# Will this change to a Trainium2 kernel pass its check?

The kernel runs 3 model parts in a row (w2v, aftf, olmo1) on the 8 cores of one Trainium2 chip. It is written with Tile and Bass and kept as a source tree under src/, which a build step joins into one file. The check builds it, runs it in the instruction-level simulator with the race detector on, and compares the outputs with a reference. The source before the change passes.

## The change

~~~diff
--- a/src/aftf/groups.py
+++ b/src/aftf/groups.py
@@ -1,8 +1,11 @@
 from types import SimpleNamespace
 from src.aftf.config import BA, BM, BUP, EPS, GA, GM, MINE
-ENTER = SimpleNamespace(T=MINE, z="zg2", h="x1_s", vec="vec2", gain=GA, bias=BA, bank=0)
-GROUP = SimpleNamespace(
-    T=MINE, mix="mix2_d", w="wo2", x="xC", z="zg2", h="h2_s", scratch="stg2", row=1, vec="vec2", gain=GM, bias=BM, eps=EPS, after="bd2", bank=0,
-    hd="h2_d", wup="wup2", hid="hid2", bup=BUP, wdn="wdn2", ps="p2_s", pd="p2_d", y="y2", all="y2_all",
-)
+ENTER = SimpleNamespace(T=MINE, at=0, z="zg2", h="x1_s", vec="vec2", gain=GA, bias=BA, bank=0)
+PROJECT = SimpleNamespace(T=MINE, mix="mix2_d", w="wo2", x="xC", z="zg2", scratch="stg2", row=1, eps=EPS, after="bd2", bank=0)
+def stripe(h):
+    return SimpleNamespace(
+        T=32, at=32 * h, z="zg2", h=f"h2_s{h}", vec="vec2", gain=GM, bias=BM, bank=2 * h, hd=f"h2_d{h}", wup="wup2", hid=f"hid2_{h}", bup=BUP,
+        wdn="wdn2", ps=f"p2_{h}_s", pd=f"p2_{h}_d", x="xC", y="y2",
+    )
+STRIPES = (stripe(0), stripe(1))
 
--- a/src/aftf/plan.py
+++ b/src/aftf/plan.py
@@ -20,12 +20,12 @@
     "mix2_s": (119 * KB, (128, 8, 64), BF16, 10, 12),
     "mix2_d": (120 * KB, (128, 8, 64), BF16, 10, 12),
     "xC": (110 * KB, (64, 1024), F32, 8, 15),
-    "zg2": (116 * KB, (64, 1024), BF16, 8, 15),
-    "h2_s": (124 * KB + 512, (128, 8, 64), BF16, 12, 14),
-    "h2_d": (127 * KB, (128, 8, 512), BF16, 12, 14),
-    "hid2": (155 * KB, (128, 4, 512), BF16, 14, 14),
-    "p2_s": (165 * KB, (128, 8, 512), BF16, 14, 15),
-    "p2_d": (173 * KB, (128, 8, 512), BF16, 14, 15),
+    "zg2": (205 * KB, (64, 1024), BF16, 8, 15),
+    **{f"h2_s{h}": (124 * KB + 512 + 512 * h, (128, 8, 32), BF16, 12, 14) for h in range(2)},
+    **{f"h2_d{h}": ((127 + 4 * h) * KB, (128, 8, 256), BF16, 10, 14) for h in range(2)},
+    **{f"hid2_{h}": ((155 + 2 * h) * KB, (128, 4, 256), BF16, 14, 14) for h in range(2)},
+    **{f"p2_{h}_s{j}": ((165 + 4 * h + 2 * j) * KB, (128, 8, 128), BF16, 14, 15) for h in range(2) for j in range(2)},
+    **{f"p2_{h}_d{j}": ((173 + 4 * h + 2 * j) * KB, (128, 8, 128), BF16, 10, 15) for h in range(2) for j in range(2)},
     "y2": (193 * KB, (64, 1024), BF16, 15, 17),
     "bo2": (199 * KB, (64, 1024), BF16, 5, 8),
     "bd2": (201 * KB, (64, 1024), BF16, 5, 15),
--- a/src/common/arena.py
+++ b/src/common/arena.py
@@ -1,5 +1,5 @@
 from src.common.types import BF16, F32
-SIZE = 205 * 1024
+SIZE = 207 * 1024
 PAIRS = 4
 def width(shape, dtype):
     n = 4 if dtype == F32 else 2
--- a/src/common/finish.py
+++ b/src/common/finish.py
@@ -2,16 +2,16 @@
 from src.common.types import ALU
 def run(K, p):
     nc, a, T = K.nc, K.A, p.T
-    pd, x, y = a[p.pd], a[p.x], a[p.y]
+    x, y, rows = a[p.x], a[p.y], slice(p.at, p.at + T)
     with section(K, "finish_" + p.y) as s:
         for half in range(2):
             ps, cols = a.bank(p.bank + half), slice(512 * half, 512 * half + 512)
+            pd = a[f"{p.pd}{half}"]
             for j in range(4):
                 for r in range(8):
-                    c = T * (4 * half + j)
-                    mm = nc.tensor.matmul(ps[0:T, 128 * j : 128 * j + 128], lhsT=pd[:, r, c : c + T], rhs=a["ident"][:, :], start=r == 0, stop=r == 7)
+                    mm = nc.tensor.matmul(ps[rows, 128 * j : 128 * j + 128], lhsT=pd[:, r, T * j : T * j + T], rhs=a["ident"][:, :], start=r == 0, stop=r == 7)
             s.dve.wait(s.pe.tick(mm))
-            s.dve.tick(nc.vector.tensor_tensor(out=y[:, cols], in0=x[:, cols], in1=ps[0:T, :], op=ALU.add))
-        s.last(s.pe, pd, a["ident"])
+            s.dve.tick(nc.vector.tensor_tensor(out=y[rows, cols], in0=x[rows, cols], in1=ps[rows, :], op=ALU.add))
+            s.last(s.pe, pd, a["ident"])
         s.last(s.dve, x, y, a.pair[p.bank // 2])
 
--- a/src/common/mlp.py
+++ b/src/common/mlp.py
@@ -24,11 +24,13 @@
                 mm = nc.tensor.matmul(ps, lhsT=w[:, k, 128 * j : 128 * j + 128], rhs=cols, start=k == 0, stop=k == 7)
             s.act.wait(s.pe.tick(mm))
             b, out = a[p.vec][:, p.bup + j : p.bup + j + 1], hid[:, j, r0 * T : r0 * T + nr * T]
+            s.last(s.pe, h, w)
+            s.last(s.act, hid, a[p.vec], a.pair[3])
             banks.give(s.act.tick(nc.scalar.activation(out=out, in_=ps, func=ACTF.Gelu_apprx_tanh, bias=b)))
             yield
 def down(K, s, p, banks, tiles):
     nc, a, T = K.nc, K.A, p.T
-    w, hid, out = a[p.wdn], a[p.hid], a[p.ps]
+    w, hid = a[p.wdn], a[p.hid]
     s.pe.wait(*banks.emptied[-1:])
     for j in tiles:
         for r0, nr in chunks(T):
@@ -37,22 +39,21 @@
                 mm = nc.tensor.matmul(ps, lhsT=w[:, k, 128 * j : 128 * j + 128], rhs=hid[:, k, r0 * T : r0 * T + nr * T], start=k == 0, stop=k == 3)
             e, copy = ((s.dve, nc.vector.tensor_copy), (s.act, nc.scalar.copy))[banks.i % 2]
             e.wait(s.pe.tick(mm))
-            banks.give(e.tick(copy(out[:, r0 : r0 + nr, T * j : T * j + T], ps.rearrange("p (s t) -> p s t", t=T))))
+            out = a[f"{p.ps}{j // 4}"]
+            s.last(s.pe, w, hid)
+            s.last(e, out, a.pair[3])
+            banks.give(e.tick(copy(out[:, r0 : r0 + nr, T * (j % 4) : T * (j % 4) + T], ps.rearrange("p (s t) -> p s t", t=T))))
             yield
 def run(K, p, ups=(), downs=(), beside=None, loads=()):
     a = K.A
     with section(K, f"mlp_{p.hid}_{len(ups)}{len(downs)}") as s:
-        banks, other = Banks(K, s), beside and beside(K, s)
-        for n, steps in ((2, up(K, s, p, banks, ups)), (1, down(K, s, p, banks, downs))):
-            for i, _ in enumerate(steps):
+        banks = Banks(K, s)
+        if beside:
+            beside.into(s)
+        for other, steps in ((None, up(K, s, p, banks, ups)), (beside, down(K, s, p, banks, downs))):
+            for _ in steps:
                 if banks.i == 1:
                     K.stream.put(K, s, loads, (s.pe, 1))
-                for _ in range(n if other else 0):
+                if other:
                     other.step()
-        if other:
-            other.close()
-        s.last(s.pe, *([a[p.hd], a[p.wup]] if ups else []), *([a[p.wdn]] if downs else []), a[p.hid])
-        s.last(s.act, a[p.hid], *([a[p.vec]] if ups else []), a.pair[3], *([a[p.ps]] if downs else []))
-        if downs:
-            s.last(s.dve, a[p.ps], a.pair[3])
 
--- a/src/common/project.py
+++ b/src/common/project.py
@@ -26,8 +26,8 @@
     z, h, vec, ps = a[p.z], a[p.h], a[p.vec], a.half(p.bank + 2)
     with section(K, "columns_" + p.h) as s:
         for k in range(8):
-            x = z[0:T, :].rearrange("p (f k) -> p f k", k=8)[:, :, k]
-            step = nc.tensor.transpose(ps[:, T * k : T * k + T], x, a["ident"][0:T, 0:T])
+            x = z[p.at : p.at + T, :].rearrange("p (f k) -> p f k", k=8)[:, :, k]
+            step = nc.tensor.transpose(ps[:, T * k : T * k + T], x, a["ident"][p.at : p.at + T, p.at : p.at + T])
         s.dve.wait(s.pe.tick(step))
         for k in range(8):
             s1, s2 = vec[:, p.gain + k : p.gain + k + 1], vec[:, p.bias + k : p.bias + k + 1]
--- a/src/common/section.py
+++ b/src/common/section.py
@@ -3,30 +3,31 @@
 def whole(t):
     return t[tuple(slice(None) for _ in t.shape)]
 class Clock:
-    def __init__(self, engine, sem):
-        self.engine, self.sem, self.n, self.seen = engine, sem, 0, {}
+    def __init__(self, section, engine, sem):
+        self.section, self.engine, self.sem, self.n, self.seen = section, engine, sem, 0, {}
     def tick(self, step):
         step.then_inc(self.sem, 1)
         self.n += 1
         return self, self.n
     def wait(self, *marks):
         for clock, n in marks:
-            if self.seen.get(clock, 0) < n:
+            if clock.section is self.section and self.seen.get(clock, 0) < n:
                 self.seen[clock] = n
                 self.engine.wait_ge(clock.sem, n)
 class Section:
     def __init__(self, nc, sems, done):
-        self.done, self.at_end, self.loads = done, [], {}
-        self.sp = Clock(nc.sync, None)
-        self.clocks = [Clock(getattr(nc, e), s) for e, s in zip(ENGINES, sems)]
+        self.done, self.at_end, self.loads = done, {}, {}
+        self.sp = Clock(self, nc.sync, None)
+        self.clocks = [Clock(self, getattr(nc, e), sem) for e, sem in zip(ENGINES, sems)]
         self.pe, self.act, self.dve, self.pool = self.clocks
     def free(self, mark, *tensors):
         self.done.setdefault((mark[0].sem, mark[1]), []).extend(map(whole, tensors))
     def last(self, clock, *tensors):
-        self.at_end.append((clock, tensors))
+        for t in tensors:
+            self.at_end[clock, t.name] = t
     def close(self):
-        for clock, tensors in self.at_end:
-            self.free((clock, clock.n), *tensors)
+        for (clock, _), t in self.at_end.items():
+            self.free((clock, clock.n), t)
         for c in self.clocks:
             if c.n:
                 self.done.setdefault((c.sem, c.n), [])
--- a/src/olmo1/plan.py
+++ b/src/olmo1/plan.py
@@ -7,7 +7,7 @@
     **{f"upw{i}": (GATE_AT[i] * KB + 8 * KB, (128, 2, 8, 256), BF16, (8, 9, 12, 13)[i], 16) for i in range(4)},
     **{f"dn{i}": (DOWN_AT[i] * KB, (128, 8, 2, 256), BF16, (15, 15, 14, 14)[i], 17) for i in range(4)},
     "z3_s": (67 * KB, (128, 16, 32), BF16, 15, 16),
-    "z3_d": (135 * KB, (128, 8, 512), BF16, 15, 16),
+    "z3_d": (135 * KB, (128, 8, 512), BF16, 11, 16),
     "sel": (42 * KB, (32, 224), BF16, 14, 17),
     "sel_f": (43 * KB, (32, 224), F32, 14, 14),
     "res3": (20 * KB, (32, 8, 256), BF16, 16, 17),
--- a/src/schedule.py
+++ b/src/schedule.py
@@ -22,11 +22,12 @@
             stages(K)
 def stages(K):
     a, load_ = K.A, K.stream.issue
-    A, B, C = GROUP["A"], GROUP["B"], aftf_groups.GROUP
+    A, B, (C, D) = GROUP["A"], GROUP["B"], aftf_groups.STRIPES
     load_(K, "first", load.first(K))
     load.vectors(K)
+    load.biases(K)
     consts.make(K)
-    with exchange.round_of(K, 8, "h0_d0", "h0_d1", "mixA_d", "mixB_d", "hA_d", "hB_d", "pA_d", "x1_d"):
+    with exchange.round_of(K, 9, "h0_d0", "h0_d1", "mixA_d", "mixB_d", "hA_d", "hB_d", "pA_d0", "pA_d1", "x1_d"):
         w2v_enter.run(K, 0)
         load.cast(K)
         for b in range(2):
@@ -34,59 +35,76 @@
             gather_rows(K, f"h0_d{b}", f"h0_s{b}")
             if b == 0:
                 w2v_enter.run(K, 1)
+        load.residual(K)
         qkv.run(K, 0)
         qkv.run(K, 1, load.second(K) + aftf_load.early(K))
-        load.biases(K)
-        load.residual(K)
-        attend.run(K, w2v.A, (0, 1))
+        both = attend.Attend(K, (w2v.A, w2v.B))
+        attend.steps(K, both, 12)
         scatter(K, "mixA_d", "mixA_s")
         aftf_load.vectors(K)
         olmo1_load.vectors(K)
         aftf_load.biases(K)
+        attend.steps(K, both, 3)
         project.run(K, A)
+        attend.steps(K, both, 2)
         project.columns(K, A)
         gather_rows(K, "hA_d", "hA_s")
-        mlp.run(K, A, range(4), range(8), beside=lambda K, s: attend.Attend(K, s, w2v.B, (0, 1)))
-        scatter(K, "pA_d", "pA_s")
+        attend.steps(K, both, 4)
+        mlp.run(K, A, range(4))
+        mlp.run(K, A, downs=range(4), beside=both)
+        scatter(K, "pA_d0", "pA_s0")
+        mlp.run(K, A, downs=range(4, 8))
+        scatter(K, "pA_d1", "pA_s1")
         scatter(K, "mixB_d", "mixB_s")
         near.run(K)
+        finish.run(K, A)
+        enter.run(K, a["yA"])
+        load_(K, "olmo1_0", olmo1_load.gate_up(K, 0))
         project.run(K, B)
-        finish.run(K, A)
-        load_(K, "aftf_late", aftf_load.late(K) + olmo1_load.gate_up(K, 0))
-        enter.run(K, a["yA"])
+        project.columns(K, aftf_groups.ENTER)
+        gather_rows(K, "x1_d", "x1_s")
         project.columns(K, B)
         gather_rows(K, "hB_d", "hB_s")
-        project.columns(K, aftf_groups.ENTER)
-        gather_rows(K, "x1_d", "x1_s")
+        load_(K, "aftf_late", aftf_load.late(K))
+    mix.run(K)
     mlp.run(K, B, range(4), loads=olmo1_load.gate_up(K, 1))
-    with exchange.round_of(K, 5, "y0_root", "mix2_d", "h2_d", "p2_d", "pB_d"):
-        mix.run(K)
+    with exchange.round_of(K, 11, "y0_root", "mix2_d", "h2_d0", "h2_d1", "p2_0_d0", "p2_0_d1", "p2_1_d0", "p2_1_d1", "pB_d0", "pB_d1", "z3_d"):
         scatter(K, "mix2_d", "mix2_s")
-        stores.send_stripes(K, a["y0_root"], w2v.A.stripes, a["yA"])
-        mlp.run(K, B, downs=(0, 1, 2, 3, 4))
-        project.run(K, C)
-        mlp.run(K, B, downs=(5, 6))
-        project.columns(K, C)
-        gather_rows(K, "h2_d", "h2_s")
-        mlp.run(K, B, downs=(7,))
-        scatter(K, "pB_d", "pB_s")
-        mlp.run(K, C, range(4), range(8), loads=olmo1_load.gate_up(K, 2) + olmo1_load.gate_up(K, 3))
-        scatter(K, "p2_d", "p2_s")
-    with exchange.round_of(K, 3, "y0_root", "y1_root", "z3_d"):
-        finish.run(K, B)
-        load_(K, "olmo1_4", olmo1_load.down(K, 0) + olmo1_load.down(K, 1) + olmo1_load.down(K, 2) + olmo1_load.down(K, 3))
+        mlp.run(K, B, downs=(0, 1, 2, 3))
+        project.run(K, aftf_groups.PROJECT)
+        mlp.run(K, B, downs=(4, 5))
+        for p in (C, D):
+            project.columns(K, p)
+            gather_rows(K, p.hd, p.h)
+        mlp.run(K, B, downs=(6, 7))
+        mlp.run(K, C, range(4), range(4), loads=olmo1_load.gate_up(K, 2) + olmo1_load.gate_up(K, 3))
+        scatter(K, "p2_0_d0", "p2_0_s0")
+        mlp.run(K, C, downs=range(4, 8))
+        scatter(K, "p2_0_d1", "p2_0_s1")
+        mlp.run(K, D, range(4))
         finish.run(K, C)
         olmo1_enter.run(K, a["y2"])
+        mlp.run(K, D, downs=range(2))
         olmo1_enter.columns(K)
         exchange.gather(K, a["z3_d"][:, :, :], a["z3_s"][:, :, :].rearrange("p c t -> p (c t)"))
-        stores.send_stripes(K, a["y0_root"], w2v.B.stripes, a["yB"])
-        stores.send_stripes(K, a["y1_root"], ((0, 1), (256, 1)), a["y2"])
-    down.selector(K)
-    with exchange.round_of(K, 6, "res3", "hid3_d0", "hid3_d1", "hid3_d2", "hid3_d3", "y2_root"):
+        scatter(K, "pB_d0", "pB_s0")
+        scatter(K, "pB_d1", "pB_s1")
+        mlp.run(K, D, downs=range(2, 8))
+        scatter(K, "p2_1_d0", "p2_1_s0")
+        scatter(K, "p2_1_d1", "p2_1_s1")
+        stores.send_stripes(K, a["y0_root"], w2v.A.stripes, a["yA"])
+    with exchange.round_of(K, 8, "y0_root", "y1_root", "res3", "hid3_d0", "hid3_d1", "hid3_d2", "hid3_d3", "y2_root"):
+        finish.run(K, B)
+        finish.run(K, D)
         scatter(K, "res3", "y2c")
+        down.selector(K)
+        load_(K, "olmo1_4", olmo1_load.down(K, 0) + olmo1_load.down(K, 1) + olmo1_load.down(K, 2) + olmo1_load.down(K, 3))
         for q in range(4):
             gateup.quarter(K, q)
             exchange.gather(K, a[f"hid3_d{q}"][:, :, :], a[f"hid3_s{q}"][:, :, :].rearrange("p j t -> p (j t)"))
+            if q == 0:
+                stores.send_stripes(K, a["y0_root"], w2v.B.stripes, a["yB"])
+                stores.send_stripes(K, a["y1_root"], ((0, 1), (256, 1)), a["y2"])
         stores.store(K, 0, a["y0_root"])
         stores.store(K, 1, a["y1_root"])
         down.run(K)
--- a/src/w2v/attend.py
+++ b/src/w2v/attend.py
@@ -3,7 +3,7 @@
 from src.w2v.config import BLOCK
 def units(g, b):
     q0, n = g.spans[b]
-    return [(b, e, q0 + 128 * i, 128 * i) for i in range(n // 128) for e in range(2)] + [(b, None, q0 + n - 64, n - 64)]
+    return [(g, b, e, q0 + 128 * i, 128 * i) for i in range(n // 128) for e in range(2)] + [(g, b, None, q0 + n - 64, n - 64)]
 def pieces(g, b):
     q, end = g.spans[b][0], sum(g.spans[b])
     while q < end:
@@ -11,84 +11,89 @@
         yield q - g.spans[b][0], q // 256, q % 256 // 32, (stop - q) // 32
         q = stop
 class Attend:
-    def __init__(self, K, s, g, blocks):
-        self.K, self.s, self.g, self.blocks, self.i = K, s, g, blocks, 0
-        self.todo = [u for b in blocks for u in units(g, b)]
-        self.ends = {sum(u[0] <= b for u in self.todo): b for b in blocks}
+    def __init__(self, K, groups):
+        self.K, self.s, self.i = K, None, 0
+        self.todo = [u for g in groups for b in range(2) for u in units(g, b)]
         self.exps, self.scaled, self.flipped, self.copied, self.mixed = [], [], [], [], []
+    def into(self, s):
+        self.s = s
+        return self
+    def ends(self, i):
+        return 0 <= i < len(self.todo) and (i + 1 == len(self.todo) or self.todo[i + 1][:2] != self.todo[i][:2])
     def step(self):
-        K, s, g, i, n, copied = self.K, self.s, self.g, self.i, len(self.todo), self.copied
+        K, s, i, n = self.K, self.s, self.i, len(self.todo)
         if i < n:
-            self.exps.append(weigh(K, s, g, self.todo[i], i, self.exps[i - 2 : i - 1], self.flipped[i - 4 : i - 3]))
+            self.exps.append(weigh(K, s, self.todo[i], i, self.exps[-2:-1], self.flipped[i - 4 : i - 3]))
         if 0 <= i - 1 < n:
             self.scaled.append(scale(K, s, i - 1, self.exps[i - 1]))
         if 0 <= i - 4 < n:
-            copied.append(copy(K, s, self.todo[i - 4], i - 4, self.flipped[i - 4]))
+            self.copied.append(copy(K, s, self.todo[i - 4], i - 4, self.flipped[i - 4]))
         if 0 <= i - 3 < n:
-            self.flipped.append(flip(K, s, i - 3, self.scaled[i - 3], copied[-1:]))
-        if i - 4 in self.ends:
-            self.mixed.append(mix(K, s, g, self.ends[i - 4], copied[i - 6 : i - 4], self.mixed[-1:]))
+            self.flipped.append(flip(K, s, i - 3, self.scaled[i - 3], self.copied[-1:]))
+        if self.ends(i - 4):
+            self.mixed.append(mix(K, s, *self.todo[i - 4][:2], self.copied[-2:], self.mixed[-1:]))
         self.i += 1
-        return self.i < n + 5
-    def close(self):
-        while self.step():
-            pass
-        s, g, a, blocks = self.s, self.g, self.K.A, self.blocks
-        s.last(s.pe, a["q" + g.name], a["kT"], a["v"], a["ident"], *(a[f"p{i}"] for i in range(4)), *(a[f"pT{2 * b + e}"] for b in blocks for e in range(2)))
-        s.last(s.dve, a[f"mix{g.name}_s"], a["att1"], a.pair[2])
-        s.last(s.act, a.pair[0], a.pair[1], a.pair[2])
-def weigh(K, s, g, unit, i, pair_free, p_free):
+def weigh(K, s, unit, i, pair_free, p_free):
     nc, a = K.nc, K.A
-    b, e, q0, _ = unit
-    q, kT, ps, p, st = a["q" + g.name], a["kT"], a.pair[i % 2], a[f"p{i % 4}"], a["att1"][:, i, :]
+    g, b, e, q0, _ = unit
+    q, kT, pair, p, att = a["q" + g.name], a["kT"], a.pair[i % 2], a[f"p{i % 4}"], a["att1"]
+    st = att[:, i, :]
     s.pe.wait(*pair_free)
     for half in range(2):
         c = BLOCK * b + 320 * half
         for e1 in (0, 1) if e is None else (e,):
             rows = slice(64 * e1, 64 * e1 + 64)
-            out, cols = (ps[rows, half, 0:320], slice(q0, q0 + 64)) if e is None else (ps[:, half, 0:320], slice(q0, q0 + 128))
+            out, cols = (pair[rows, half, 0:320], slice(q0, q0 + 64)) if e is None else (pair[:, half, 0:320], slice(q0, q0 + 128))
             step = nc.tensor.matmul(out, lhsT=q[rows, cols], rhs=kT[rows, c : c + 320], start=True, stop=True)
     s.dve.wait(s.pe.tick(step))
-    top = s.dve.tick(nc.vector.tensor_reduce(out=st[:, 0:1], in_=ps[:, :, 0:320], axis=AX.XY, op=ALU.max, negate=True))
+    top = s.dve.tick(nc.vector.tensor_reduce(out=st[:, 0:1], in_=pair[:, :, 0:320], axis=AX.XY, op=ALU.max, negate=True))
     s.act.wait(top, *p_free)
     out = p[:, :].rearrange("p (h c) -> p h c", h=2)
-    return s.act.tick(nc.scalar.activation(out=out, in_=ps[:, :, 0:320], func=ACTF.Exp, bias=st[:, 0:1], scale=1.0, accum_out=st[:, 1:2]))
+    s.last(s.pe, q, kT)
+    s.last(s.act, pair, att, p)
+    return s.act.tick(nc.scalar.activation(out=out, in_=pair[:, :, 0:320], func=ACTF.Exp, bias=st[:, 0:1], scale=1.0, accum_out=st[:, 1:2]))
 def scale(K, s, i, ready):
-    nc, p, st = K.nc, K.A[f"p{i % 4}"], K.A["att1"][:, i, :]
+    nc, p, att = K.nc, K.A[f"p{i % 4}"], K.A["att1"]
+    st = att[:, i, :]
     s.dve.wait(ready)
     s.dve.wait(s.dve.tick(nc.vector.reciprocal(st[:, 2:3], st[:, 1:2])))
+    s.last(s.dve, p, att)
     return s.dve.tick(nc.vector.tensor_scalar(out=p[:, :], in0=p[:, :], scalar1=st[:, 2:3], scalar2=None, op0=ALU.mult))
 def flip(K, s, i, ready, bank_free):
     nc, p, ps = K.nc, K.A[f"p{i % 4}"], K.A.half(4)
     s.pe.wait(ready, *bank_free)
     for r in range(5):
         step = nc.tensor.transpose(ps[:, 128 * r : 128 * r + 128], p[:, 128 * r : 128 * r + 128], K.A["ident"][:, :])
+    s.last(s.pe, p, K.A["ident"], K.A.pair[2])
     return s.pe.tick(step)
 def copy(K, s, unit, i, ready):
     nc, a = K.nc, K.A
-    b, e, _, c = unit
+    _, b, e, _, c = unit
     cols = a.half(4)[:, 0:640].rearrange("p (r t) -> p r t", r=5)
     clock, put = (s.dve, nc.vector.tensor_copy) if i % 4 == 3 else (s.act, nc.scalar.copy)
     clock.wait(ready)
-    if e is None:
-        put(a[f"pT{2 * b}"][:, :, c : c + 64], cols[:, :, 0:64])
-        return clock.tick(put(a[f"pT{2 * b + 1}"][:, :, c : c + 64], cols[:, :, 64:128]))
-    return clock.tick(put(a[f"pT{2 * b + e}"][:, :, c : c + 128], cols))
+    for e1 in (0, 1) if e is None else (e,):
+        pT, n = a[f"pT{2 * b + e1}"], 64 if e is None else 128
+        step = put(pT[:, :, c : c + n], cols[:, :, 64 * e1 : 64 * e1 + 64] if e is None else cols)
+        s.last(clock, pT, a.pair[2])
+    return clock.tick(step)
 def mix(K, s, g, b, ready, bank_free):
     nc, a, n = K.nc, K.A, g.spans[b][1]
-    out = a.bank(5)[:, 0:n]
+    out, mixed = a.bank(5)[:, 0:n], a[f"mix{g.name}_s"]
     s.pe.wait(*ready, *bank_free)
     for r in range(5):
         for e in range(2):
-            rows = slice(64 * e, 64 * e + 64)
-            step = nc.tensor.matmul(out[rows, :], lhsT=a["v"][:, 5 * b + r, rows], rhs=a[f"pT{2 * b + e}"][:, r, 0:n], start=r == 0, stop=r == 4)
+            rows, pT = slice(64 * e, 64 * e + 64), a[f"pT{2 * b + e}"]
+            step = nc.tensor.matmul(out[rows, :], lhsT=a["v"][:, 5 * b + r, rows], rhs=pT[:, r, 0:n], start=r == 0, stop=r == 4)
+            s.last(s.pe, pT, a["v"])
     s.dve.wait(s.pe.tick(step))
     for c, h, s0, ns in pieces(g, b):
-        dst = a[f"mix{g.name}_s"][:, s0 : s0 + ns, 32 * h : 32 * h + 32]
-        src = out[:, c : c + 32 * ns].rearrange("p (s i) -> p s i", i=32)
-        step = nc.vector.tensor_copy(dst, src)
+        step = nc.vector.tensor_copy(mixed[:, s0 : s0 + ns, 32 * h : 32 * h + 32], out[:, c : c + 32 * ns].rearrange("p (s i) -> p s i", i=32))
+    s.last(s.dve, mixed, a.pair[2])
     return s.dve.tick(step)
-def run(K, g, blocks):
-    with section(K, f"attend{g.name}{blocks[0]}") as s:
-        Attend(K, s, g, blocks).close()
+def steps(K, attend, n):
+    with section(K, f"attend{attend.i}") as s:
+        attend.into(s)
+        for _ in range(n):
+            attend.step()
 
--- a/src/w2v/enter.py
+++ b/src/w2v/enter.py
@@ -3,7 +3,7 @@
 from src.common.section import section
 from src.w2v.config import EPS
 from src.w2v.load import BA, GA
-COLUMNS = [SimpleNamespace(T=80, z=f"xe{b}", h=f"h0_s{b}", vec="vec1", gain=GA, bias=BA, bank=2 * b) for b in range(2)]
+COLUMNS = [SimpleNamespace(T=80, at=0, z=f"xe{b}", h=f"h0_s{b}", vec="vec1", gain=GA, bias=BA, bank=2 * b) for b in range(2)]
 def run(K, b):
     nc, a = K.nc, K.A
     x, sc = a[f"xe{b}"], a["st1"][0:80, b, :]
--- a/src/w2v/groups.py
+++ b/src/w2v/groups.py
@@ -5,7 +5,7 @@
     n = g.name
     return SimpleNamespace(
         T=g.mine, mix=f"mix{n}_d", w="wo1", x="x" + n, z="zg", h=f"h{n}_s", scratch="stg1", row="AB".index(n), vec="vec1", gain=GM, bias=BM, eps=EPS,
-        after="bd1", bank=bank, hd=f"h{n}_d", wup="wup1", hid="hid" + n, bup=BUP, wdn="wdn1", ps=f"p{n}_s", pd=f"p{n}_d", y="y" + n, all=f"y{n}_all",
+        after="bd1", bank=bank, hd=f"h{n}_d", wup="wup1", hid="hid" + n, bup=BUP, wdn="wdn1", ps=f"p{n}_s", pd=f"p{n}_d", y="y" + n, at=0,
     )
 GROUP = {"A": names(A, 0), "B": names(B, 0)}
 
--- a/src/w2v/load.py
+++ b/src/w2v/load.py
@@ -9,14 +9,13 @@
         t = K.A[f"xe{b}"]
         out.append((t, t[0:64, :], x[bass.ds(K.rank * 64 + 640 * b, 64), :]))
         out.append((t, t[64:80, :], x[bass.ds(K.rank * 16 + 640 * b + 512, 16), :]))
-    return out + [folded(K, f"w{n}1", "w2v_w_" + n) for n in "kqv"]
-def second(K):
-    rest = []
     for g in (A, B):
         t = K.A[f"x{g.name}b"]
         for h, (start, step) in enumerate(g.stripes):
-            rest.append((t, t[32 * h : 32 * h + 32, :], rows(K.ins["w2v_x"], start, step, K.rank * 32, 32)))
-    return rest + [blocked(K, "wo1", "w2v_w_o"), folded(K, "wup1", "w2v_w_up"), blocked(K, "wdn1", "w2v_w_down")]
+            out.append((t, t[32 * h : 32 * h + 32, :], rows(x, start, step, K.rank * 32, 32)))
+    return out + [folded(K, f"w{n}1", "w2v_w_" + n) for n in "vkq"]
+def second(K):
+    return [blocked(K, "wo1", "w2v_w_o"), folded(K, "wup1", "w2v_w_up"), blocked(K, "wdn1", "w2v_w_down")]
 def vectors(K):
     nc, i, s = K.nc, K.ins, K.A["vec1_b"]
     for name, c, n in (("g_a", GA, 8), ("b_a", BA, 8), ("b_q", BQ, 1), ("b_k", BK, 1), ("b_v", BV, 1), ("g_m", GM, 8), ("b_m", BM, 8)):
@@ -31,5 +30,5 @@
 def residual(K):
     for g in (A, B):
         x = K.A["x" + g.name]
-        K.nc.gpsimd.tensor_tensor(out=x[:, :], in0=K.A[f"x{g.name}b"][:, :], in1=K.A["bo1"][0 : g.mine, :], op=ALU.add)
+        K.nc.vector.tensor_tensor(out=x[:, :], in0=K.A[f"x{g.name}b"][:, :], in1=K.A["bo1"][0 : g.mine, :], op=ALU.add)
 
--- a/src/w2v/plan.py
+++ b/src/w2v/plan.py
@@ -34,10 +34,10 @@
     "hB_d": (143 * KB, (128, 8, 768), BF16, 0, 9),
     "hidA": (155 * KB, (128, 4, 512), BF16, 6, 6),
     "hidB": (159 * KB, (128, 4, 768), BF16, 9, 11),
-    "pA_s": (165 * KB, (128, 8, 512), BF16, 6, 8),
-    "pA_d": (173 * KB, (128, 8, 512), BF16, 0, 8),
-    "pB_s": (181 * KB, (128, 8, 768), BF16, 11, 13),
-    "pB_d": (143 * KB, (128, 8, 768), BF16, 11, 13),
+    **{f"pA_s{h}": (165 * KB + 4096 * h, (128, 8, 256), BF16, 6, 8) for h in range(2)},
+    **{f"pA_d{h}": (173 * KB + 4096 * h, (128, 8, 256), BF16, 0, 8) for h in range(2)},
+    **{f"pB_s{h}": (181 * KB + 6144 * h, (128, 8, 384), BF16, 11, 13) for h in range(2)},
+    **{f"pB_d{h}": (143 * KB + 6144 * h, (128, 8, 384), BF16, 11, 13) for h in range(2)},
     "yA": (193 * KB, (64, 1024), BF16, 8, 10),
     "yB": (195 * KB, (96, 1024), BF16, 13, 14),
     "vec1_b": (199 * KB, (128, 40), BF16, 0, 0),
~~~

## Review

The diff reorders src/schedule.py, splits p and h tiles, and moves the starting phase of several tiles in two plan files. This look asks how src/schedule.py before the change orders the sections, rounds and loads, and which module supplies stores.

~~~text
$ cat -n src/schedule.py | sed -n '1,80p'
1	from src.aftf import enter, mix, near
2	from src.aftf import groups as aftf_groups
3	from src.aftf import load as aftf_load
4	from src.aftf import plan as aftf_plan
5	from src.common import arena, consts, exchange, finish, mlp, project, stores
6	from src.common.context import Kernel
7	from src.olmo1 import down, gateup
8	from src.olmo1 import enter as olmo1_enter
9	from src.olmo1 import load as olmo1_load
10	from src.olmo1 import plan as olmo1_plan
11	from src.w2v import attend, load, qkv
12	from src.w2v import enter as w2v_enter
13	from src.w2v import config as w2v
14	from src.w2v import plan as w2v_plan
15	from src.w2v.groups import GROUP
16	PLAN = {**consts.PLAN, **w2v_plan.PLAN, **aftf_plan.PLAN, **olmo1_plan.PLAN}
17	def run(tc, ins, outs):
18	    nc = tc.nc
19	    with nc.sbuf_tensor("arena", [128, arena.SIZE // 4], arena.F32) as slab:
20	        K = Kernel(tc, ins, outs, arena.Arena(nc, slab, PLAN))
21	        with tc.manual_schedule():
22	            stages(K)
23	def stages(K):
24	    a, load_ = K.A, K.stream.issue
25	    A, B, C = GROUP["A"], GROUP["B"], aftf_groups.GROUP
26	    load_(K, "first", load.first(K))
27	    load.vectors(K)
28	    consts.make(K)
29	    with exchange.round_of(K, 8, "h0_d0", "h0_d1", "mixA_d", "mixB_d", "hA_d", "hB_d", "pA_d", "x1_d"):
30	        w2v_enter.run(K, 0)
31	        load.cast(K)
32	        for b in range(2):
33	            project.columns(K, w2v_enter.COLUMNS[b])
34	            gather_rows(K, f"h0_d{b}", f"h0_s{b}")
35	            if b == 0:
36	                w2v_enter.run(K, 1)
37	        qkv.run(K, 0)
38	        qkv.run(K, 1, load.second(K) + aftf_load.early(K))
39	        load.biases(K)
40	        load.residual(K)
41	        attend.run(K, w2v.A, (0, 1))
42	        scatter(K, "mixA_d", "mixA_s")
43	        aftf_load.vectors(K)
44	        olmo1_load.vectors(K)
45	        aftf_load.biases(K)
46	        project.run(K, A)
47	        project.columns(K, A)
48	        gather_rows(K, "hA_d", "hA_s")
49	        mlp.run(K, A, range(4), range(8), beside=lambda K, s: attend.Attend(K, s, w2v.B, (0, 1)))
50	        scatter(K, "pA_d", "pA_s")
51	        scatter(K, "mixB_d", "mixB_s")
52	        near.run(K)
53	        project.run(K, B)
54	        finish.run(K, A)
55	        load_(K, "aftf_late", aftf_load.late(K) + olmo1_load.gate_up(K, 0))
56	        enter.run(K, a["yA"])
57	        project.columns(K, B)
58	        gather_rows(K, "hB_d", "hB_s")
59	        project.columns(K, aftf_groups.ENTER)
60	        gather_rows(K, "x1_d", "x1_s")
61	    mlp.run(K, B, range(4), loads=olmo1_load.gate_up(K, 1))
62	    with exchange.round_of(K, 5, "y0_root", "mix2_d", "h2_d", "p2_d", "pB_d"):
63	        mix.run(K)
64	        scatter(K, "mix2_d", "mix2_s")
65	        stores.send_stripes(K, a["y0_root"], w2v.A.stripes, a["yA"])
66	        mlp.run(K, B, downs=(0, 1, 2, 3, 4))
67	        project.run(K, C)
68	        mlp.run(K, B, downs=(5, 6))
69	        project.columns(K, C)
70	        gather_rows(K, "h2_d", "h2_s")
71	        mlp.run(K, B, downs=(7,))
72	        scatter(K, "pB_d", "pB_s")
73	        mlp.run(K, C, range(4), range(8), loads=olmo1_load.gate_up(K, 2) + olmo1_load.gate_up(K, 3))
74	        scatter(K, "p2_d", "p2_s")
75	    with exchange.round_of(K, 3, "y0_root", "y1_root", "z3_d"):
76	        finish.run(K, B)
77	        load_(K, "olmo1_4", olmo1_load.down(K, 0) + olmo1_load.down(K, 1) + olmo1_load.down(K, 2) + olmo1_load.down(K, 3))
78	        finish.run(K, C)
79	        olmo1_enter.run(K, a["y2"])
80	        olmo1_enter.columns(K)
~~~

That printed the old order up to line 80: three exchange rounds around mix, with pB_d, mix2_d, h2_d and p2_d in the second and z3_d in the third. It left open how rounds work. This look reads src/common/exchange.py, imported there, for how round_of, gather and scatter order senders, receivers and counts, and what a round of 11 tiles would need.

~~~text
$ cat -n src/common/exchange.py | sed -n '1,80p'
1	from contextlib import contextmanager
2	from concourse import mybir
3	from concourse.replica_groups import get_cc_xor_peer_info
4	from src.common.section import whole
5	from src.common.types import CORES, GROUPS
6	@contextmanager
7	def round_of(K, transfers, *filled):
8	    outs = [whole(K.A[n]) for n in filled]
9	    with K.tc.collective(replica_groups=GROUPS, shared_outs=outs, sems=transfers) as cc:
10	        K.round = (cc, iter(cc.sems))
11	        yield
12	        assert next(K.round[1], None) is None, "the round has transfers left"
13	def send(K, dst, src, **how):
14	    cc, sems = K.round
15	    arrived = next(sems)
16	    with K.nc.named_scope("send_" + src.tensor.name):
17	        inc = cc.remote_dma_broadcast_einops(dst, src, remote_sem=arrived, **how)
18	        cc.wait_inc(arrived, inc, acquire=[dst])
19	def gather(K, dst, src):
20	    send(K, dst, src, repeat="R p c -> S p R c")
21	def scatter(K, dst, src):
22	    send(K, dst, src, rearrange="R p S c -> S p R c")
23	def to_root(K, dst, parts):
24	    cc, sems = K.round
25	    arrived = next(sems)
26	    for place, src in parts(0):
27	        K.nc.gpsimd.dma_start(out=place, in_=src)
28	    for arm in K.tc.SwitchCoreId([mybir.EngineType.Pool], n=128):
29	        rank = arm.logical % CORES
30	        if rank:
31	            peer = get_cc_xor_peer_info(arm.logical, rank)
32	            for place, src in parts(rank):
33	                cc.remote_dma(place, src, remote_sem=arrived, pid=peer.peer_pid, routing_id=peer.peer_routing_id, dma_engine_mask=peer.peer_dma_mask)
34	        else:
35	            masks = [get_cc_xor_peer_info(arm.logical + r, r).peer_dma_mask for r in range(1, CORES)]
36	            cc.wait_entry_barrier(synchronizes=[whole(dst)])
37	            cc.wait_inc(arrived, len(parts(0)) * sum(m.bit_count() for m in masks), acquire=[whole(dst)])
~~~

The order of the old rounds is known from src/schedule.py. The diff raises SIZE in src/common/arena.py and moves tiles by byte and phase. This look asks how the arena places tiles, what it does with the two phase numbers in a plan row, and how pairs, banks and halves map to PSUM.

~~~text
$ cat -n src/common/arena.py | sed -n '1,60p'
1	from src.common.types import BF16, F32
2	SIZE = 205 * 1024
3	PAIRS = 4
4	def width(shape, dtype):
5	    n = 4 if dtype == F32 else 2
6	    for d in shape[1:]:
7	        n *= d
8	    return n
9	def check(plan):
10	    rows = [(o, o + width(s, t), a, b, n) for n, (o, s, t, a, b) in plan.items()]
11	    for i, (lo, hi, a, b, n) in enumerate(rows):
12	        assert hi <= SIZE and lo % 32 == 0, f"{n} ends at {hi}"
13	        for lo2, hi2, a2, b2, n2 in rows[:i]:
14	            assert hi <= lo2 or hi2 <= lo or b < a2 or b2 < a, f"{n} and {n2} share bytes in stages {max(a, a2)}..{min(b, b2)}"
15	class Arena:
16	    def __init__(self, nc, slab, plan):
17	        check(plan)
18	        base = nc.lookup_mloc(slab).addr
19	        self.t = {n: nc.alloc_sbuf_tensor_at(n, list(s), t, offset=base + o) for n, (o, s, t, _, _) in plan.items()}
20	        for name, shape in (("y0_root", [1280, 1024]), ("y1_root", [512, 1024]), ("y2_root", [256, 2048])):
21	            self.t[name] = nc.dram_tensor(name, shape, BF16)
22	        self.pair = [nc.alloc_psum_tensor(f"pair{i}", [128, 2, 512], F32) for i in range(PAIRS)]
23	    def __getitem__(self, name):
24	        return self.t[name]
25	    def bank(self, i):
26	        return self.pair[i // 2][:, i % 2, :]
27	    def half(self, i):
28	        return self.pair[i // 2][:, i % 2, :].bitcast(BF16)
~~~

The arena checks plan rows pairwise on their stage interval and so trusts the two stage numbers; round_of takes one semaphore per transfer, and to_root copies parts(0) by gpsimd and calls wait_entry_barrier in the root's arm. This look reads stores.send_stripes, whose call sites the diff moves, and asks which places of y0_root and y1_root it writes.

~~~text
$ cat -n src/common/stores.py | sed -n '1,40p'
1	from src.common import exchange
2	from src.w2v.config import rows
3	def send_stripes(K, dst, stripes, src):
4	    def parts(rank):
5	        return [(rows(dst, first, step, 32 * rank, 32), src[32 * h : 32 * h + 32, :]) for h, (first, step) in enumerate(stripes)]
6	    exchange.to_root(K, dst, parts)
7	def send_columns(K, dst, src):
8	    exchange.to_root(K, dst, lambda rank: [(dst[:, 256 * rank : 256 * rank + 256].rearrange("(i p) n -> p i n", i=2), src[:, :, :])])
9	def store(K, out, src):
10	    with K.tc.If(K.rank == 0):
11	        K.nc.sync.dma_start(out=K.outs[out][:, :], in_=src[:, :])
~~~

Stage numbers in the plan rows decide which tiles may share bytes, and the diff changes several of them while adding many tiles. This look asks, from the plan rows touched in the diff, for every plan row in src/ with its offset and stage interval, to be set against the new call order.

~~~text
$ grep -rnE 'KB.*(BF16|F32), [0-9(]|_AT = |^ +\*\*\{f|SIZE' src
src/olmo1/plan.py:3:GATE_AT = (0, 46, 86, 70)
src/olmo1/plan.py:4:DOWN_AT = (26, 34, 181, 143)
src/olmo1/plan.py:6:    **{f"gate{i}": (GATE_AT[i] * KB, (128, 2, 8, 256), BF16, (8, 9, 12, 13)[i], 16) for i in range(4)},
src/olmo1/plan.py:7:    **{f"upw{i}": (GATE_AT[i] * KB + 8 * KB, (128, 2, 8, 256), BF16, (8, 9, 12, 13)[i], 16) for i in range(4)},
src/olmo1/plan.py:8:    **{f"dn{i}": (DOWN_AT[i] * KB, (128, 8, 2, 256), BF16, (15, 15, 14, 14)[i], 17) for i in range(4)},
src/olmo1/plan.py:9:    "z3_s": (67 * KB, (128, 16, 32), BF16, 15, 16),
src/olmo1/plan.py:10:    "z3_d": (135 * KB, (128, 8, 512), BF16, 15, 16),
src/olmo1/plan.py:11:    "sel": (42 * KB, (32, 224), BF16, 14, 17),
src/olmo1/plan.py:12:    "sel_f": (43 * KB, (32, 224), F32, 14, 14),
src/olmo1/plan.py:13:    "res3": (20 * KB, (32, 8, 256), BF16, 16, 17),
src/olmo1/plan.py:14:    **{f"hid3_s{q}": ((173 + q) * KB, (128, 2, 256), BF16, 16, 17) for q in range(4)},
src/olmo1/plan.py:15:    **{f"hid3_d{q}": ((102 + 8 * q) * KB, (128, 8, 512), BF16, 16, 17) for q in range(4)},
src/olmo1/plan.py:16:    "sg0": (178 * KB, (128, 256), F32, 16, 16),
src/olmo1/plan.py:17:    "sg1": (179 * KB, (128, 256), F32, 16, 16),
src/olmo1/plan.py:18:    "y3": (177 * KB, (128, 2, 256), BF16, 17, 17),
src/olmo1/plan.py:19:    "y2c": (151 * KB, (32, 8, 256), BF16, 15, 17),
src/olmo1/plan.py:20:    "vec3": (197 * KB + 320, (128, 16), F32, 0, 15),
src/olmo1/plan.py:21:    "vec3_b": (197 * KB + 384, (128, 16), BF16, 0, 5),
src/schedule.py:19:    with nc.sbuf_tensor("arena", [128, arena.SIZE // 4], arena.F32) as slab:
src/common/arena.py:2:SIZE = 205 * 1024
src/common/arena.py:12:        assert hi <= SIZE and lo % 32 == 0, f"{n} ends at {hi}"
src/common/consts.py:4:    "ident": (203 * KB, (128, 128), BF16, 0, 17),
src/common/consts.py:5:    "power": (203 * KB + 256, (128, 8), F32, 0, 17),
src/common/consts.py:6:    "ones": (204 * KB, (1, 512), BF16, 0, 17),
src/common/consts.py:7:    "ident_f": (64 * KB + 512, (128, 128), F32, 0, 0),
src/aftf/plan.py:4:    "pos": (42 * KB, (128, 4, 512), BF16, 0, 9),
src/aftf/plan.py:5:    "nearT": (16 * KB, (128, 4, 512), BF16, 6, 10),
src/aftf/plan.py:6:    "wq2": (22 * KB, (128, 8, 128), BF16, 0, 10),
src/aftf/plan.py:7:    "wk2": (24 * KB, (128, 8, 128), BF16, 0, 10),
src/aftf/plan.py:8:    "wv2": (20 * KB, (128, 8, 128), BF16, 0, 10),
src/aftf/plan.py:9:    "wup2": (26 * KB, (128, 8, 512), BF16, 0, 14),
src/aftf/plan.py:10:    "wdn2": (34 * KB, (128, 4, 1024), BF16, 0, 14),
src/aftf/plan.py:11:    "wo2": (70 * KB, (128, 8, 1024), BF16, 8, 12),
src/aftf/plan.py:12:    "x1_s": (123 * KB + 512, (128, 8, 64), BF16, 8, 10),
src/aftf/plan.py:13:    "x1_d": (135 * KB, (128, 8, 512), BF16, 0, 10),
src/aftf/plan.py:14:    "heT": (62 * KB, (128, 512), BF16, 10, 10),
src/aftf/plan.py:15:    "hvT": (63 * KB, (128, 512), BF16, 10, 10),
src/aftf/plan.py:16:    "sig": (64 * KB, (128, 512), BF16, 10, 10),
src/aftf/plan.py:17:    "heN": (65 * KB, (128, 4, 128), BF16, 10, 10),
src/aftf/plan.py:18:    "hvN": (66 * KB, (128, 4, 128), BF16, 10, 10),
(105 lines in all)
~~~

The diff rewrites Clock, Section.last and Section.close in src/common/section.py. The hunk does not show the section context manager, nor who consumes done. This look asks how a section's marks and done entries become release points, and how the semaphores are shared from one section to the next.

~~~text
$ cat -n src/common/section.py | sed -n '1,70p'
1	from contextlib import contextmanager
2	ENGINES = ("tensor", "scalar", "vector", "gpsimd")
3	def whole(t):
4	    return t[tuple(slice(None) for _ in t.shape)]
5	class Clock:
6	    def __init__(self, engine, sem):
7	        self.engine, self.sem, self.n, self.seen = engine, sem, 0, {}
8	    def tick(self, step):
9	        step.then_inc(self.sem, 1)
10	        self.n += 1
11	        return self, self.n
12	    def wait(self, *marks):
13	        for clock, n in marks:
14	            if self.seen.get(clock, 0) < n:
15	                self.seen[clock] = n
16	                self.engine.wait_ge(clock.sem, n)
17	class Section:
18	    def __init__(self, nc, sems, done):
19	        self.done, self.at_end, self.loads = done, [], {}
20	        self.sp = Clock(nc.sync, None)
21	        self.clocks = [Clock(getattr(nc, e), s) for e, s in zip(ENGINES, sems)]
22	        self.pe, self.act, self.dve, self.pool = self.clocks
23	    def free(self, mark, *tensors):
24	        self.done.setdefault((mark[0].sem, mark[1]), []).extend(map(whole, tensors))
25	    def last(self, clock, *tensors):
26	        self.at_end.append((clock, tensors))
27	    def close(self):
28	        for clock, tensors in self.at_end:
29	            self.free((clock, clock.n), *tensors)
30	        for c in self.clocks:
31	            if c.n:
32	                self.done.setdefault((c.sem, c.n), [])
33	@contextmanager
34	def section(K, name):
35	    done = {}
36	    with K.nc.named_scope(name), K.tc.tile_critical(name=name, done=done):
37	        s = Section(K.nc, K.sems, done)
38	        yield s
39	        s.close()
~~~

The three results: send_stripes writes rows to root by gpsimd; 40 of 105 grep lines came, aftf cut off; each section() is given K.sems. Open hazards: hid3_d1 (118 KB end) over xC at 110 KB once finish D follows round 3's opening; y2c at 151 KB inside pB_d1; the 207 KB arena; marks skipped across sections. How do src/w2v/plan.py rows place att1, xB, p and pT?

~~~text
$ cat -n src/w2v/plan.py | sed -n '1,60p'
1	from src.common.types import BF16, F32
2	KB = 1024
3	PLAN = {
4	    **{f"xe{b}": ((155 + 2 * b) * KB, (80, 1024), BF16, 0, 0) for b in range(2)},
5	    **{f"h0_s{b}": (159 * KB + 1280 * b, (128, 8, 80), BF16, 0, 1) for b in range(2)},
6	    **{f"h0_d{b}": (10 * KB * b, (128, 8, 640), BF16, 0, 1) for b in range(2)},
7	    "wq1": (121 * KB, (128, 8, 128), BF16, 0, 1),
8	    "wk1": (123 * KB, (128, 8, 128), BF16, 0, 1),
9	    "wv1": (125 * KB, (128, 8, 128), BF16, 0, 1),
10	    "vT": (190 * KB, (128, 640), BF16, 1, 1),
11	    "qA": (46 * KB, (128, 512), BF16, 1, 6),
12	    "qB": (47 * KB, (128, 768), BF16, 1, 6),
13	    "kT": (48 * KB + 512, (128, 1280), BF16, 1, 6),
14	    "v": (51 * KB, (128, 10, 128), BF16, 1, 6),
15	    "p0": (54 * KB, (128, 640), BF16, 2, 6),
16	    "p1": (54 * KB + 1280, (128, 640), BF16, 2, 6),
17	    "p2": (54 * KB + 2560, (128, 640), BF16, 2, 6),
18	    "p3": (54 * KB + 3840, (128, 640), BF16, 2, 6),
19	    **{f"pT{i}": ((0, 181)[i // 2] * KB + 4480 * (i % 2), (128, 5, 448), BF16, 2, 6) for i in range(4)},
20	    "wo1": (70 * KB, (128, 8, 1024), BF16, 0, 7),
21	    "wup1": (86 * KB, (128, 8, 512), BF16, 0, 9),
22	    "wdn1": (94 * KB, (128, 4, 1024), BF16, 0, 11),
23	    "xA": (102 * KB, (64, 1024), F32, 0, 8),
24	    "xB": (106 * KB, (96, 1024), F32, 0, 13),
25	    "xAb": (110 * KB, (64, 1024), BF16, 0, 1),
26	    "xBb": (112 * KB, (96, 1024), BF16, 0, 1),
27	    "mixA_s": (114 * KB, (128, 8, 64), BF16, 2, 4),
28	    "mixA_d": (115 * KB, (128, 8, 64), BF16, 0, 4),
29	    "mixB_s": (116 * KB, (128, 8, 96), BF16, 3, 7),
30	    "mixB_d": (117 * KB + 512, (128, 8, 96), BF16, 0, 7),
31	    "hA_s": (121 * KB, (128, 8, 64), BF16, 4, 6),
32	    "hB_s": (122 * KB, (128, 8, 96), BF16, 7, 9),
33	    "hA_d": (127 * KB, (128, 8, 512), BF16, 0, 6),
34	    "hB_d": (143 * KB, (128, 8, 768), BF16, 0, 9),
35	    "hidA": (155 * KB, (128, 4, 512), BF16, 6, 6),
36	    "hidB": (159 * KB, (128, 4, 768), BF16, 9, 11),
37	    "pA_s": (165 * KB, (128, 8, 512), BF16, 6, 8),
38	    "pA_d": (173 * KB, (128, 8, 512), BF16, 0, 8),
39	    "pB_s": (181 * KB, (128, 8, 768), BF16, 11, 13),
40	    "pB_d": (143 * KB, (128, 8, 768), BF16, 11, 13),
41	    "yA": (193 * KB, (64, 1024), BF16, 8, 10),
42	    "yB": (195 * KB, (96, 1024), BF16, 13, 14),
43	    "vec1_b": (199 * KB, (128, 40), BF16, 0, 0),
44	    "vec1": (197 * KB, (128, 40), F32, 0, 13),
45	    "bo1": (66 * KB, (96, 1024), BF16, 0, 1),
46	    "bd1": (68 * KB, (96, 1024), BF16, 0, 13),
47	    "st1": (62 * KB + 512, (128, 2, 16), F32, 0, 1),
48	    "stg1": (197 * KB + 768, (128, 2, 16), F32, 4, 13),
49	    "att1": (63 * KB, (128, 20, 4), F32, 2, 6),
50	    "zg": (64 * KB, (96, 1024), BF16, 4, 7),
51	}
~~~

xB lies at 106 to 110 KB, inside hid3_d0 (102 KB plus 8 KB), and xC at 110 to 114 KB, inside hid3_d1; pB_d1 at 149 to 155 KB covers y2c; att1 has shape (128, 20, 4). What Tile does when a tile sharing bytes with an open round's outputs is accessed may matter for the outcome. This look, from round_of's shared_outs argument, asks where the docs explain it.

~~~text
$ grep -rnE 'shared_outs|wait_entry_barrier' docs
(library or docs, not printed)
~~~

Docs name one place, line 87 of docs/trainium-docs/programming-models/02-tile.md: in its part on pool reuse, it treats remote writes into a tile as users unseen by Tile, and asks that the signal allowing them list the tile. That leaves open what happens to a later local access to those bytes. This look asks how that page orders accesses, overlapping addresses, collectives and tile_critical marks.

~~~text
$ cat -n docs/trainium-docs/programming-models/02-tile.md | sed -n '60,125p'
(library or docs, not printed)
~~~

Line 87 asks the signal that lets other cores write a tile to list that tile, and line 118 says that inside a tile_critical body Tile puts no waits from one instruction to the next; neither says what later accesses get. Next hazard: y2c (151 to 155 KB) against pB_d1 (149 to 155 KB), named in src/olmo1/plan.py and the diff. Which lines in src/olmo1 write y2c, relative to olmo1_enter.run, which the diff moves ahead of the pB scatter?

~~~text
$ grep -rnE 'y2c|z3_s|z3_d|def |\ba\["res3"\]' src/olmo1
src/olmo1/down.py:3:def selector(K):
src/olmo1/down.py:8:def run(K):
src/olmo1/down.py:10:    sel, res, y, dn = a["sel"], a["res3"], a["y3"], [a[f"dn{q}"] for q in range(4)]
src/olmo1/gateup.py:3:def quarter(K, q):
src/olmo1/gateup.py:5:    z, hid = a["z3_d"], a[f"hid3_s{q}"]
src/olmo1/plan.py:9:    "z3_s": (67 * KB, (128, 16, 32), BF16, 15, 16),
src/olmo1/plan.py:10:    "z3_d": (135 * KB, (128, 8, 512), BF16, 15, 16),
src/olmo1/plan.py:19:    "y2c": (151 * KB, (32, 8, 256), BF16, 15, 17),
src/olmo1/enter.py:5:def run(K, y):
src/olmo1/enter.py:14:def columns(K):
src/olmo1/enter.py:16:    z, z3, vec, ps = a["zg2"], a["z3_s"], a["vec3"], a.half(2)
src/olmo1/enter.py:27:            step = nc.vector.tensor_copy(a["y2c"][:, 4 * h : 4 * h + 4, :].rearrange("p s n -> p (s n)"), a["y2"][0:32, :])
src/olmo1/enter.py:30:        s.last(s.dve, vec, a["y2"], a["y2c"])
src/olmo1/load.py:1:def vectors(K):
src/olmo1/load.py:5:def gate_up(K, q):
src/olmo1/load.py:13:def down(K, q):
~~~

Line 27 of src/olmo1/enter.py copies y2 rows 0 to 31 into y2c on the vector engine, before the pB scatter in the changed order, and round 2 lists pB_d1 from its opening. This look asks whether the z3_s mark, which the z3_d gather reads, falls before or after that copy, so whether z3's arrival orders the copy before a peer's pB_d1 write.

~~~text
$ cat -n src/olmo1/enter.py | sed -n '1,40p'
1	from src.common import norms
2	from src.common.section import section
3	from src.common.types import ALU
4	from src.olmo1.config import EPS
5	def run(K, y):
6	    nc, a = K.nc, K.A
7	    sc, z, x = a["stg2"][0:32, 2, :], a["zg2"], y[0:32, :]
8	    with section(K, "enter_olmo1") as s:
9	        ready = norms.mean_var(s, nc, sc, norms.stats(s, nc, x, sc))
10	        s.dve.wait(norms.rstd(s, nc, sc, EPS, a["power"][0:32, 0:1], ready))
11	        s.dve.tick(norms.normalize(nc, z[0:32, :], x, sc))
12	        s.last(s.dve, y, z, a["stg2"])
13	        s.last(s.pool, a["power"])
14	def columns(K):
15	    nc, a = K.nc, K.A
16	    z, z3, vec, ps = a["zg2"], a["z3_s"], a["vec3"], a.half(2)
17	    with section(K, "columns_olmo1") as s:
18	        for k in range(8):
19	            x = z[0:32, :].rearrange("p (f k) -> p f k", k=8)[:, :, k]
20	            step = nc.tensor.transpose(ps[:, 32 * k : 32 * k + 32], x, a["ident"][0:32, 0:32])
21	        s.dve.wait(s.pe.tick(step))
22	        for c in range(16):
23	            src = ps[:, 32 * (c % 8) : 32 * (c % 8) + 32]
24	            step = nc.vector.tensor_scalar(out=z3[:, c, :], in0=src, scalar1=vec[:, c : c + 1], scalar2=None, op0=ALU.mult)
25	        s.dve.tick(step)
26	        for h in range(2):
27	            step = nc.vector.tensor_copy(a["y2c"][:, 4 * h : 4 * h + 4, :].rearrange("p s n -> p (s n)"), a["y2"][0:32, :])
28	        s.dve.tick(step)
29	        s.last(s.pe, z, a["ident"])
30	        s.last(s.dve, vec, a["y2"], a["y2c"])
31	        s.free((s.dve, 1), z3, a.pair[1])
~~~

Line 31 of src/olmo1/enter.py frees z3_s at vector tick 1, before the y2c copy of line 27, so z3's arrival does not order that copy before a peer's pB_d1 write. Another hazard stands: y2 and yA both lie at 193 KB, and yA is now sent after finish C. Do the docs say how the simulator detects races across cores and reads of replaced bytes?

~~~text
$ grep -rnE '[Rr]ace detect|[Rr]ace condition|data race|another tensor|detect_race|uninitiali[sz]ed|stale' docs
(library or docs, not printed)
~~~

The docs results point to orderly reuse of raw memory through another tensor (02-tile.md line 437) and a 208 KB SBUF ceiling (01-sbuf.md line 290), but did not show the simulator's rule for races across cores. Open by those lines: y2c against pB_d1, and xB and xC against hid3_d0 and hid3_d1. Likely to fire: yA overwritten by y2 before its send. Does the run stop at that read?

## Verdict

1. The change moves the send of yA from just after the mix2_d scatter to the end of round 2, behind finish C.
2. src/w2v/plan.py line 41 puts yA at 193 KB; the diff's y2 row is also at 193 KB, with the same shape and type. The check at src/common/arena.py lines 9-14 trusts typed stages: yA still ends at 10, y2 starts at 15, so it stays silent.
3. Before, the send preceded any y2 write. Now finish C writes y2 rows 0 to 31 first, then send_stripes (src/common/stores.py lines 3-6) and to_root (src/common/exchange.py lines 23-37) read those rows as yA. A wait at that read cannot restore them.
4. y2c (151 KB) lies inside pB_d1 (149 to 155 KB). src/olmo1/enter.py line 27 writes it before the pB scatter; line 31 frees z3_s earlier, so a peer's write is likely unordered with it. Open as a data race.
5. Finish B reads xB (106 to 110 KB) and finish D reads xC (110 to 114 KB) after round 3 lists hid3_d0 (102 to 110 KB) and hid3_d1. Open as a race.
6. att1 has shape (128, 20, 4); the unit count was not read, so open but light. SIZE of 207 KB is below 208 KB.
7. Step 3 weighs most because it should fire on every run: the simulator likely reports yA's bytes as y2's. A data race from step 4 is the main alternative.

Forecast: bad read.

## The check

~~~text
tile_stack_w2v_aftf_olmo1.py: 35 modules, 1036 lines
E   concourse.bass_interp.WorkerFailure: Worker process crashed during simulation: 1 (exit code 1), 2 (exit code 1), 3 (exit code 1), 4 (exit code 1), 5 (exit code 1), 7 (exit code 1), 8 (exit code 1)
E   Worker 1 raised RuntimeError: Attempt to read data for sbuf tensor timed_kernel/yA_145 (id: 58) accessed memory that's potentially conflicting with
E     - timed_kernel/y2_189 (debug: Some(OpDebugInfo(OpDebugInfoData { op_name: None, tensorizer_id: None, filename: Some("tile_stack_w2v_aftf_olmo1.py"), lineno: Some(377), bass_funcname: Some("common_arena__Arena.__init__"), kernel_name: Some("test_tile_stack_w2v_aftf_olmo1:timed_kernel"), 
E    [len(self.mem_ids) = 140]
E   caused by RuntimeError: in instruction I-2242: OpDebugInfo(OpDebugInfoData { op_name: None, tensorizer_id: None, filename: Some("tile_stack_w2v_aftf_olmo1.py"), lineno: Some(430), bass_funcname: Some("common_exchange__to_root"), kernel_name: Some("test_tile_stack_w2v_aftf_olmo1:timed_kernel"), 
E   (The other workers' errors are in this exception's `raised`, and on stderr.)
1 failed
~~~

## Finding the cause

The run stopped at to_root's read of yA over bytes last written through y2, as step 3 of the verdict said. The printed output shows worker 1's error; crashed workers are 1 to 5, 7 and 8. Before a patch, this look in check.log asks whether the other workers raised the same read or some other conflict, such as y2c or xB.

~~~text
$ grep -rnE 'Attempt to read|RaceCondition|SemaphoreRace|potentially conflicting|in instruction I-|timed_kernel/[a-zA-Z0-9_]+ \(debug' check.log
17:RuntimeError: in instruction I-2242: OpDebugInfo(OpDebugInfoData { op_name: None, tensorizer_id: None, filename: Some("tile_stack_w2v_aftf_olmo1.py"), lineno: Some(430), bass_funcname: Some("common_exchange__to_root"), kernel_name: Some("test_tile_stack_w2v_aftf_olmo1:timed_kernel"
33:RuntimeError: Attempt to read data for sbuf tensor timed_kernel/yA_145 (id: 58) accessed memory that's potentially conflicting with
37:RuntimeError: in instruction I-2242: OpDebugInfo(OpDebugInfoData { op_name: None, tensorizer_id: None, filename: Some("tile_stack_w2v_aftf_olmo1.py"), lineno: Some(430), bass_funcname: Some("common_exchange__to_root"), kernel_name: Some("test_tile_stack_w2v_aftf_olmo1:timed_kernel"
53:RuntimeError: Attempt to read data for sbuf tensor timed_kernel/yA_145 (id: 58) accessed memory that's potentially conflicting with
57:RuntimeError: in instruction I-2242: OpDebugInfo(OpDebugInfoData { op_name: None, tensorizer_id: None, filename: Some("tile_stack_w2v_aftf_olmo1.py"), lineno: Some(430), bass_funcname: Some("common_exchange__to_root"), kernel_name: Some("test_tile_stack_w2v_aftf_olmo1:timed_kernel"
73:RuntimeError: Attempt to read data for sbuf tensor timed_kernel/yA_145 (id: 58) accessed memory that's potentially conflicting with
77:RuntimeError: in instruction I-2242: OpDebugInfo(OpDebugInfoData { op_name: None, tensorizer_id: None, filename: Some("tile_stack_w2v_aftf_olmo1.py"), lineno: Some(430), bass_funcname: Some("common_exchange__to_root"), kernel_name: Some("test_tile_stack_w2v_aftf_olmo1:timed_kernel"
93:RuntimeError: Attempt to read data for sbuf tensor timed_kernel/yA_145 (id: 58) accessed memory that's potentially conflicting with
97:RuntimeError: in instruction I-2242: OpDebugInfo(OpDebugInfoData { op_name: None, tensorizer_id: None, filename: Some("tile_stack_w2v_aftf_olmo1.py"), lineno: Some(430), bass_funcname: Some("common_exchange__to_root"), kernel_name: Some("test_tile_stack_w2v_aftf_olmo1:timed_kernel"
113:RuntimeError: Attempt to read data for sbuf tensor timed_kernel/yA_145 (id: 58) accessed memory that's potentially conflicting with
117:RuntimeError: in instruction I-2242: OpDebugInfo(OpDebugInfoData { op_name: None, tensorizer_id: None, filename: Some("tile_stack_w2v_aftf_olmo1.py"), lineno: Some(430), bass_funcname: Some("common_exchange__to_root"), kernel_name: Some("test_tile_stack_w2v_aftf_olmo1:timed_kernel
133:RuntimeError: Attempt to read data for sbuf tensor timed_kernel/yA_145 (id: 58) accessed memory that's potentially conflicting with
[cut]
~~~

Each line printed from check.log names the read of yA or instruction I-2242; none of the printed lines names y2c or xB. One possible patch places the yA send before finish C. This look asks which lines of the changed src/schedule.py stand between the mix2 scatter and finish C.

~~~text
$ cat -n src/schedule.py | sed -n '64,118p'
64	        project.columns(K, aftf_groups.ENTER)
65	        gather_rows(K, "x1_d", "x1_s")
66	        project.columns(K, B)
67	        gather_rows(K, "hB_d", "hB_s")
68	        load_(K, "aftf_late", aftf_load.late(K))
69	    mix.run(K)
70	    mlp.run(K, B, range(4), loads=olmo1_load.gate_up(K, 1))
71	    with exchange.round_of(K, 11, "y0_root", "mix2_d", "h2_d0", "h2_d1", "p2_0_d0", "p2_0_d1", "p2_1_d0", "p2_1_d1", "pB_d0", "pB_d1", "z3_d"):
72	        scatter(K, "mix2_d", "mix2_s")
73	        mlp.run(K, B, downs=(0, 1, 2, 3))
74	        project.run(K, aftf_groups.PROJECT)
75	        mlp.run(K, B, downs=(4, 5))
76	        for p in (C, D):
77	            project.columns(K, p)
78	            gather_rows(K, p.hd, p.h)
79	        mlp.run(K, B, downs=(6, 7))
80	        mlp.run(K, C, range(4), range(4), loads=olmo1_load.gate_up(K, 2) + olmo1_load.gate_up(K, 3))
81	        scatter(K, "p2_0_d0", "p2_0_s0")
82	        mlp.run(K, C, downs=range(4, 8))
83	        scatter(K, "p2_0_d1", "p2_0_s1")
84	        mlp.run(K, D, range(4))
85	        finish.run(K, C)
86	        olmo1_enter.run(K, a["y2"])
87	        mlp.run(K, D, downs=range(2))
88	        olmo1_enter.columns(K)
89	        exchange.gather(K, a["z3_d"][:, :, :], a["z3_s"][:, :, :].rearrange("p c t -> p (c t)"))
90	        scatter(K, "pB_d0", "pB_s0")
91	        scatter(K, "pB_d1", "pB_s1")
92	        mlp.run(K, D, downs=range(2, 8))
93	        scatter(K, "p2_1_d0", "p2_1_s0")
94	        scatter(K, "p2_1_d1", "p2_1_s1")
95	        stores.send_stripes(K, a["y0_root"], w2v.A.stripes, a["yA"])
96	    with exchange.round_of(K, 8, "y0_root", "y1_root", "res3", "hid3_d0", "hid3_d1", "hid3_d2", "hid3_d3", "y2_root"):
97	        finish.run(K, B)
98	        finish.run(K, D)
99	        scatter(K, "res3", "y2c")
100	        down.selector(K)
101	        load_(K, "olmo1_4", olmo1_load.down(K, 0) + olmo1_load.down(K, 1) + olmo1_load.down(K, 2) + olmo1_load.down(K, 3))
102	        for q in range(4):
103	            gateup.quarter(K, q)
104	            exchange.gather(K, a[f"hid3_d{q}"][:, :, :], a[f"hid3_s{q}"][:, :, :].rearrange("p j t -> p (j t)"))
105	            if q == 0:
106	                stores.send_stripes(K, a["y0_root"], w2v.B.stripes, a["yB"])
107	                stores.send_stripes(K, a["y1_root"], ((0, 1), (256, 1)), a["y2"])
108	        stores.store(K, 0, a["y0_root"])
109	        stores.store(K, 1, a["y1_root"])
110	        down.run(K)
111	        stores.send_columns(K, a["y2_root"], a["y3"])
112	    stores.store(K, 2, a["y2_root"])
113	def gather_rows(K, dst, src):
114	    exchange.gather(K, K.A[dst][:, :, :], K.A[src][:, :, :].rearrange("p k t -> p (k t)"))
115	def scatter(K, dst, src):
116	    exchange.scatter(K, K.A[dst][:, :, :], K.A[src][:, :, :])
~~~

Lines 71 to 95 of src/schedule.py show finish C at line 85 and the yA send at line 95, inside the same round of 11 transfers; the p2_0_d1 scatter at line 83 is ahead of both. y2c against pB_d1, and xB and xC against hid3_d0 and hid3_d1, stay open. Does the run get past I-2242's read with the send behind line 83?

The message names a read of yA in common_exchange__to_root, instruction I-2242, over bytes last written through y2. src/w2v/plan.py puts yA at 193 KB, (64, 1024) BF16, and the y2 row of src/aftf/plan.py has the same offset and shape. In the changed src/schedule.py, finish.run(K, C) at line 85 writes y2 rows 0 to 31; send_stripes of yA follows at line 95, so its read finds y2 in those rows. Before the change the send stood right after the mix2_d scatter, ahead of every finish into y2 in the printed schedule. Moving the send to the end of round 2 set it off. The arena check passed it because yA's row still claims stages 8 to 10 and y2's begins at 15, and the stage numbers are typed, not derived from the call order.

~~~diff
--- a/src/schedule.py
+++ b/src/schedule.py
@@ -81,6 +81,7 @@
         scatter(K, "p2_0_d0", "p2_0_s0")
         mlp.run(K, C, downs=range(4, 8))
         scatter(K, "p2_0_d1", "p2_0_s1")
+        stores.send_stripes(K, a["y0_root"], w2v.A.stripes, a["yA"])
         mlp.run(K, D, range(4))
         finish.run(K, C)
         olmo1_enter.run(K, a["y2"])
@@ -92,7 +93,6 @@
         mlp.run(K, D, downs=range(2, 8))
         scatter(K, "p2_1_d0", "p2_1_s0")
         scatter(K, "p2_1_d1", "p2_1_s1")
-        stores.send_stripes(K, a["y0_root"], w2v.A.stripes, a["yA"])
     with exchange.round_of(K, 8, "y0_root", "y1_root", "res3", "hid3_d0", "hid3_d1", "hid3_d2", "hid3_d3", "y2_root"):
         finish.run(K, B)
         finish.run(K, D)
~~~

The read of yA should now precede the first write of y2, so that message should be gone. The run may still stop later: y2c at 151 KB lies inside pB_d1 and likely is overwritten before the res3 scatter reads it. A full pass is less likely than that second conflict.

~~~text
tile_stack_w2v_aftf_olmo1.py: 35 modules, 1036 lines
E   concourse.bass_interp.WorkerRaceCondition: Worker process crashed during simulation: 1 (exit code 1), 2 (exit code 1), 3 (exit code 1), 4 (exit code 1), 5 (exit code 1), 6 (exit code 1), 8 (exit code 1)
E   Worker 1 raised bass_rust.RaceCondition: Multi-core race on timed_kernel/pB_d1_144: prior op issued by core 0, current op issued by core 3 (detected on core 0)
E   WRITE(timed_kernel/pB_d1_144) without proper synchronization with prior op WRITE(timed_kernel/y2c_225) which is core 0 DVE instruction #228, but this WRITE is only synchronized with core 0 DVE instructions through #204.
E   Prior Instruction I-2434 : DVE TensorCopy wait:S[DMAHOSTGEN2_88]>=48 out=[dt.bfloat16@timed_kernel/y2c_225_set:[[2048, 32], [1, 1024]]] in=[dt.bfloat16@timed_kernel/y2_189_set:[[1024, 32], [1, 1024]]]  layer=timed_kernel/columns_olmo1
E   Current Instruction I-2446 :  PL RemoteDMABroadcastHostgenTriggerAnt wait:S[steps_vector]>=146 out=[dt.bfloat16@timed_kernel/pB_d1_144_set:[[3072, 128], [1, 3072]]] in=[dt.bfloat16@timed_kernel/pB_s1_142_set:[[3072, 128], [1, 3072]]] contiguous_bytes=768 remote_sem=117 remote_sem_name=collective_8_88 local_sem_update=SyncUpdate(sync_type='semaphore', id=129, ant_name='DMAHOSTGEN0_88', update_mode='sem-add-imm', update_value=16, update_reg=None) src_stride_d=768 src_stride_i=262144 src_stride_j=0 dst_stride_s=768 dst_stride_i=262144 dst_stride_j=0 dim_i=128 dim_j=1 dst_shared=False cce=0 cce_dtype=0 replica_group_size=8 port_peer_only=False  layer=timed_kernel/send_timed_kernel/pB_s1_142
E   Prior WRITE AP: PhysicalAccessPattern(ap=[[2048, 32], [1, 1024]], offset=0, dtype=dt.bfloat16, dynamic_ap_info=None, memref='timed_kernel/y2c_225', memsetref='timed_kernel/y2c_225_set', shape_register=None, bass_ap=None)
E   Current WRITE AP: PhysicalAccessPattern(ap=[[3072, 128], [1, 384]], offset=1152, dtype=dt.bfloat16, dynamic_ap_info=None, memref='timed_kernel/pB_d1_144', memsetref='timed_kernel/pB_d1_144_set', shape_register=None, bass_ap=None)
E   Shadow view of prior WRITE:1444
E   Shadow view of current WRITE:1488
E   Prior Instruction Traceback:
E     File "test_sim_stack_w2v_aftf_olmo1.py", line 1161, in test_tile_stack_w2v_aftf_olmo1
E       _rtest()
E     File "test_sim_stack_w2v_aftf_olmo1.py", line 867, in test_tile_stack_w2v_aftf_olmo1
E       _ret = tile_stack_w2v_aftf_olmo1_kernel(tc, ins, outs)
E     File "src/main.py:6, in tile_stack_w2v_aftf_olmo1_kernel
E       schedule__run(tc, ins, outs)
E     File "src/schedule.py:22, in schedule__run
E       schedule__stages(K)
E     File "src/schedule.py:89, in schedule__stages
E       olmo1_enter__columns(K)
E     File "src/olmo1/enter.py:27, in olmo1_enter__columns
E       step = nc.vector.tensor_copy(a["y2c"][:, 4 * h : 4 * h + 4, :].rearrange("p s n -> p (s n)"), a["y2"][0:32, :])
E   Current Instruction Traceback:
E     File "test_sim_stack_w2v_aftf_olmo1.py", line 1161, in test_tile_stack_w2v_aftf_olmo1
E       _rtest()
E     File "test_sim_stack_w2v_aftf_olmo1.py", line 867, in test_tile_stack_w2v_aftf_olmo1
E       _ret = tile_stack_w2v_aftf_olmo1_kernel(tc, ins, outs)
E     File "src/main.py:6, in tile_stack_w2v_aftf_olmo1_kernel
E       schedule__run(tc, ins, outs)
E     File "src/schedule.py:22, in schedule__run
E       schedule__stages(K)
E     File "src/schedule.py:92, in schedule__stages
E       schedule__scatter(K, "pB_d1", "pB_s1")
E     File "src/schedule.py:116, in schedule__scatter
E       common_exchange__scatter(K, K.A[dst][:, :, :], K.A[src][:, :, :])
E     File "src/common/exchange.py:22, in common_exchange__scatter
E       common_exchange__send(K, dst, src, rearrange="R p S c -> S p R c")
E     File "src/common/exchange.py:17, in common_exchange__send
E       inc = cc.remote_dma_broadcast_einops(dst, src, remote_sem=arrived, **how)
E     File "concourse/tile.py", line 989, in remote_dma_broadcast_einops
E     File "concourse/bass.py", line 830, in remote_dma_broadcast_einops
E   (The other workers' errors are in this exception's `raised`, and on stderr.)
1 failed
~~~

The yA read is no longer in the message; the run now stops on a race of a peer's pB_d1 write with the local y2c copy at src/olmo1/enter.py line 27, as step 4 of the verdict held open. A new place for y2c needs bytes free from then on. Which rows does src/aftf/plan.py hold, including those cut off earlier?

~~~text
$ grep -rnE 'KB|for h' src/aftf/plan.py
2:KB = 1024
4:    "pos": (42 * KB, (128, 4, 512), BF16, 0, 9),
5:    "nearT": (16 * KB, (128, 4, 512), BF16, 6, 10),
6:    "wq2": (22 * KB, (128, 8, 128), BF16, 0, 10),
7:    "wk2": (24 * KB, (128, 8, 128), BF16, 0, 10),
8:    "wv2": (20 * KB, (128, 8, 128), BF16, 0, 10),
9:    "wup2": (26 * KB, (128, 8, 512), BF16, 0, 14),
10:    "wdn2": (34 * KB, (128, 4, 1024), BF16, 0, 14),
11:    "wo2": (70 * KB, (128, 8, 1024), BF16, 8, 12),
12:    "x1_s": (123 * KB + 512, (128, 8, 64), BF16, 8, 10),
13:    "x1_d": (135 * KB, (128, 8, 512), BF16, 0, 10),
14:    "heT": (62 * KB, (128, 512), BF16, 10, 10),
15:    "hvT": (63 * KB, (128, 512), BF16, 10, 10),
16:    "sig": (64 * KB, (128, 512), BF16, 10, 10),
17:    "heN": (65 * KB, (128, 4, 128), BF16, 10, 10),
18:    "hvN": (66 * KB, (128, 4, 128), BF16, 10, 10),
19:    "rden": (114 * KB, (128, 512), F32, 10, 10),
20:    "mix2_s": (119 * KB, (128, 8, 64), BF16, 10, 12),
21:    "mix2_d": (120 * KB, (128, 8, 64), BF16, 10, 12),
22:    "xC": (110 * KB, (64, 1024), F32, 8, 15),
23:    "zg2": (205 * KB, (64, 1024), BF16, 8, 15),
24:    **{f"h2_s{h}": (124 * KB + 512 + 512 * h, (128, 8, 32), BF16, 12, 14) for h in range(2)},
25:    **{f"h2_d{h}": ((127 + 4 * h) * KB, (128, 8, 256), BF16, 10, 14) for h in range(2)},
26:    **{f"hid2_{h}": ((155 + 2 * h) * KB, (128, 4, 256), BF16, 14, 14) for h in range(2)},
27:    **{f"p2_{h}_s{j}": ((165 + 4 * h + 2 * j) * KB, (128, 8, 128), BF16, 14, 15) for h in range(2) for j in range(2)},
28:    **{f"p2_{h}_d{j}": ((173 + 4 * h + 2 * j) * KB, (128, 8, 128), BF16, 10, 15) for h in range(2) for j in range(2)},
29:    "y2": (193 * KB, (64, 1024), BF16, 15, 17),
30:    "bo2": (199 * KB, (64, 1024), BF16, 5, 8),
31:    "bd2": (201 * KB, (64, 1024), BF16, 5, 15),
32:    "vec2": (197 * KB + 160, (128, 40), F32, 0, 15),
33:    "vec2_b": (198 * KB, (128, 40), BF16, 0, 5),
34:    "stg2": (197 * KB + 512, (128, 3, 16), F32, 4, 15),
35:    "negmax": (198 * KB + 512, (128, 8), F32, 5, 10),
36:    "bkrow": (198 * KB + 128, (1, 128), BF16, 0, 10),
~~~

A second hazard stays open: xB and xC are read by finish B and finish D inside round 3, whose outputs hid3_d0 and hid3_d1 cover them. Where does lib's tile.py, named in the traceback, define the collective and the entry signal that lists shared_outs?

~~~text
$ grep -rnE 'shared_outs|entry_barrier|def collective|def wait_inc|class .*[Cc]ollective' lib/concourse/tile.py
(library or docs, not printed)
~~~

The aftf rows leave 16 to 20 KB free once nearT ends at stage 10; olmo1's upw0 ends at 16 KB, res3 starts at 20 KB. The second grep pointed to line 603 of lib/concourse/tile.py, where the collective class begins. When does the entry signal fire, and does it cover accesses traced after the opening, such as finish B's read of xB?

~~~text
$ cat -n lib/concourse/tile.py | sed -n '603,682p'
(library or docs, not printed)
~~~

Lines 603 to 626 did not say whether the ready signal also waits for accesses traced after the opening. The earlier grep pointed to line 2429 of the same file, where shared_aps is formed. What do the lines ahead of it say of the signal on these tiles?

~~~text
$ cat -n lib/concourse/tile.py | sed -n '2338,2410p'
(library or docs, not printed)
~~~

The collective's set-up in lib/concourse/tile.py goes on past line 2410, and shared_aps is formed at line 2429. This look asks how the ready signal takes shared_aps at lines 2411 to 2475: as earlier users to wait for, or as a lock on the accesses that come later inside the round.

~~~text
$ cat -n lib/concourse/tile.py | sed -n '2411,2475p'
(library or docs, not printed)
~~~

Lines 2353 to 2355 of lib/concourse/tile.py put the shared tiles on the barrier's first step (on HBM pairs, on the second); neither they nor line 2429 showed a lock on later local accesses. The y2c race fits that, and xB and xC in round 3 stay open. Does a y2c at 16 KB end the pB_d1 race?

The message names core 3's write of pB_d1 on core 0, not ordered with core 0's vector copy into y2c (src/olmo1/enter.py line 27). pB_d1 lies at 143 KB plus 6144 bytes, so at 149 to 155 KB; y2c lies at 151 to 155 KB. Round 2 gives pB_d1 to peers at its opening, line 71 of src/schedule.py. Before the change the pB scatter belonged to round 2 and olmo1_enter followed in round 3, after finish B. The change puts olmo1_enter.columns ahead of the pB scatter, and z3_s is freed one vector tick before the copy, so z3's transfer does not order it. The plan's stages, 11 to 13 for pB_d1 and 15 to 17 for y2c, hid the overlap from the arena check.

~~~diff
--- a/src/olmo1/plan.py
+++ b/src/olmo1/plan.py
@@ -16,7 +16,7 @@
     "sg0": (178 * KB, (128, 256), F32, 16, 16),
     "sg1": (179 * KB, (128, 256), F32, 16, 16),
     "y3": (177 * KB, (128, 2, 256), BF16, 17, 17),
-    "y2c": (151 * KB, (32, 8, 256), BF16, 15, 17),
+    "y2c": (16 * KB, (32, 8, 256), BF16, 15, 17),
     "vec3": (197 * KB + 320, (128, 16), F32, 0, 15),
     "vec3_b": (197 * KB + 384, (128, 16), BF16, 0, 5),
 }
~~~

The race between pB_d1 and y2c should be gone, since 16 to 20 KB is past nearT's stage 10, behind upw0 and below res3. The run may then stop in round 3, likely on a race of hid3_d0 with finish B's read of xB at 106 KB, or of hid3_d1 with xC.

~~~text
tile_stack_w2v_aftf_olmo1.py: 35 modules, 1036 lines
E   concourse.bass_interp.WorkerRaceCondition: Worker process crashed during simulation: 1 (exit code 1), 2 (exit code 1), 3 (exit code 1), 4 (exit code 1), 6 (exit code 1), 7 (exit code 1)
E   Worker 1 raised bass_rust.RaceCondition: Multi-core race on timed_kernel/hid3_d0_218: prior op issued by core 0, current op issued by core 4 (detected on core 0)
E   WRITE(timed_kernel/hid3_d0_218) without proper synchronization with prior op READ(timed_kernel/xB_124) which is core 0 DVE instruction #233, but this WRITE is only synchronized with core 0 DVE instructions through #232.
E   Prior Instruction I-2539 : DVE TensorTensor wait:S[DMAHOSTGEN3_88]>=96 out=[dt.bfloat16@timed_kernel/yB_146_set:[[1024, 96], [1, 512]]] in=[dt.float32@timed_kernel/xB_124_set:[[1024, 96], [1, 512]], dt.float32@pair0_set:[[1024, 96], [1, 512]]] op=AluOpType.add  update:S[steps_vector]++1 layer=timed_kernel/finish_yB
E   Current Instruction I-2766 :  PL RemoteDMABroadcastHostgenTriggerAnt wait:S[DMAHOSTGEN1_88]>=96 out=[dt.bfloat16@timed_kernel/hid3_d0_218_set:[[4096, 128], [1, 4096]]] in=[dt.bfloat16@timed_kernel/hid3_s0_214_set:[[512, 128], [1, 512]]] contiguous_bytes=1024 remote_sem=110 remote_sem_name=collective_1_88 local_sem_update=SyncUpdate(sync_type='semaphore', id=130, ant_name='DMAHOSTGEN1_88', update_mode='sem-add-imm', update_value=16, update_reg=None) src_stride_d=0 src_stride_i=262144 src_stride_j=0 dst_stride_s=1024 dst_stride_i=262144 dst_stride_j=0 dim_i=128 dim_j=1 dst_shared=False cce=0 cce_dtype=0 replica_group_size=8 port_peer_only=False  layer=timed_kernel/send_timed_kernel/hid3_s0_214
E   Prior READ AP: PhysicalAccessPattern(ap=[[1024, 96], [1, 512]], offset=0, dtype=dt.float32, dynamic_ap_info=None, memref='timed_kernel/xB_124', memsetref='timed_kernel/xB_124_set', shape_register=None, bass_ap=None)
E   Current WRITE AP: PhysicalAccessPattern(ap=[[4096, 128], [1, 512]], offset=2048, dtype=dt.bfloat16, dynamic_ap_info=None, memref='timed_kernel/hid3_d0_218', memsetref='timed_kernel/hid3_d0_218_set', shape_register=None, bass_ap=None)
E   Shadow view of prior READ:834
E   Shadow view of current WRITE:1885
E   Prior Instruction Traceback:
E     File "test_sim_stack_w2v_aftf_olmo1.py", line 1161, in test_tile_stack_w2v_aftf_olmo1
E       _rtest()
E     File "test_sim_stack_w2v_aftf_olmo1.py", line 867, in test_tile_stack_w2v_aftf_olmo1
E       _ret = tile_stack_w2v_aftf_olmo1_kernel(tc, ins, outs)
E     File "src/main.py:6, in tile_stack_w2v_aftf_olmo1_kernel
E       schedule__run(tc, ins, outs)
E     File "src/schedule.py:22, in schedule__run
E       schedule__stages(K)
E     File "src/schedule.py:97, in schedule__stages
E       common_finish__run(K, B)
E     File "src/common/finish.py:14, in common_finish__run
E       s.dve.tick(nc.vector.tensor_tensor(out=y[rows, cols], in0=x[rows, cols], in1=ps[rows, :], op=common_types__ALU.add))
E   Current Instruction Traceback:
E     File "test_sim_stack_w2v_aftf_olmo1.py", line 1161, in test_tile_stack_w2v_aftf_olmo1
E       _rtest()
E     File "test_sim_stack_w2v_aftf_olmo1.py", line 867, in test_tile_stack_w2v_aftf_olmo1
E       _ret = tile_stack_w2v_aftf_olmo1_kernel(tc, ins, outs)
E     File "src/main.py:6, in tile_stack_w2v_aftf_olmo1_kernel
E       schedule__run(tc, ins, outs)
E     File "src/schedule.py:22, in schedule__run
E       schedule__stages(K)
E     File "src/schedule.py:104, in schedule__stages
E       common_exchange__gather(K, a[f"hid3_d{q}"][:, :, :], a[f"hid3_s{q}"][:, :, :].rearrange("p j t -> p (j t)"))
E     File "src/common/exchange.py:20, in common_exchange__gather
E       common_exchange__send(K, dst, src, repeat="R p c -> S p R c")
E     File "src/common/exchange.py:17, in common_exchange__send
E       inc = cc.remote_dma_broadcast_einops(dst, src, remote_sem=arrived, **how)
E     File "concourse/tile.py", line 989, in remote_dma_broadcast_einops
E     File "concourse/bass.py", line 830, in remote_dma_broadcast_einops
E   (The other workers' errors are in this exception's `raised`, and on stderr.)
1 failed
~~~

The pB_d1 race is no longer in the message; the run now stops on core 4's write of hid3_d0 against core 0's read of xB in finish B, which step 5 of the verdict held open. finish D reads xC inside hid3_d1 under the same signal. Does opening round 3 behind both finishes, as mix.run stands outside its round, let the run complete?

The message names core 4's write of hid3_d0 on core 0, ordered with core 0's vector engine through #232, and the earlier read of xB, #233, in finish_yB. xB lies at 106 to 110 KB and hid3_d0 at 102 to 110 KB; xC at 110 to 114 KB lies in hid3_d1, 110 to 118 KB. Opening round_of at line 96 of src/schedule.py signals that peers may write these tiles, but finish B and finish D read xB and xC at lines 97 and 98, after that signal, and core 4's hid3_d0 send needs nothing from them. Before the change finish B and finish C ran in the round of y0_root, y1_root and z3_d, and the round with the hid3_d tiles opened later. The change put finish B and the new finish D into the latter. Stages 13 and 15 against 16 hid it.

~~~diff
--- a/src/schedule.py
+++ b/src/schedule.py
@@ -93,9 +93,9 @@
         mlp.run(K, D, downs=range(2, 8))
         scatter(K, "p2_1_d0", "p2_1_s0")
         scatter(K, "p2_1_d1", "p2_1_s1")
+    finish.run(K, B)
+    finish.run(K, D)
     with exchange.round_of(K, 8, "y0_root", "y1_root", "res3", "hid3_d0", "hid3_d1", "hid3_d2", "hid3_d3", "y2_root"):
-        finish.run(K, B)
-        finish.run(K, D)
         scatter(K, "res3", "y2c")
         down.selector(K)
         load_(K, "olmo1_4", olmo1_load.down(K, 0) + olmo1_load.down(K, 1) + olmo1_load.down(K, 2) + olmo1_load.down(K, 3))
~~~

The ready signal of round 3 should now wait for the reads of xB and xC, so the hid3_d0 race should be gone and no hid3_d1 race should follow. The check likely passes; the remaining doubt is the outputs' values, which no run has yet compared.

~~~text
tile_stack_w2v_aftf_olmo1.py: 35 modules, 1036 lines
Relative error of output 0 in the simulator: 3.563e-03
Relative error of output 1 in the simulator: 4.766e-03
Relative error of output 2 in the simulator: 5.773e-03
1 passed
~~~

The fix was run again with one part left out at a time (lines of the changed kernel):
- src/olmo1/plan.py:19: needed; without it: E   concourse.bass_interp.WorkerRaceCondition: Worker process crashed during simulation: 1 (exit code 1), 2 (exit code 1), 4 (exit code 1), 5 (exit code 1), 6 (exit code 1), 7 (exit code 1), 8 (exit c
- src/schedule.py:84: needed; without it: E   AssertionError: the round has transfers left
- src/schedule.py:95: needed; without it: E   StopIteration
- src/schedule.py:97: needed; without it: E   concourse.bass_interp.WorkerRaceCondition: Worker process crashed during simulation: 2 (exit code 1), 3 (exit code 1), 5 (exit code 1), 7 (exit code 1)

## Why

The change reordered calls whose tiles share bytes, and the typed stages kept the arena check quiet. yA and y2 both start at 193 KB; finish C wrote y2 before send_stripes read yA, and the first run stopped there. With the send moved ahead, a RaceCondition named a peer's pB_d1 write against the y2c copy at 151 KB; with y2c at 16 KB, another named a peer's hid3_d0 write against finish B's read of xB. With finish B and finish D ahead of round 3, the check passed. One edit moved both, so xC against hid3_d1 was not isolated.

For these three pairs, using one tile failed after the other had overwritten it or while an open round let peers write the other; finishing with the earlier tile first, or separate bytes, held.

Read before the verdict: src/schedule.py:1-80, src/common/exchange.py:1-80, src/common/arena.py:1-60, src/common/stores.py:1-40, src/common/section.py:1-70, src/w2v/plan.py:1-60, docs/trainium-docs/programming-models/02-tile.md:60-125, src/olmo1/enter.py:1-40.
